# Will this change to a Trainium2 kernel pass its check?

The kernel runs 3 model parts in a row (falcon3, mt5d, qwen306) on the 8 cores of one Trainium2 chip. It is written with Tile and Bass and kept as a source tree under src/, which a build step joins into one file. The check builds it, runs it in the instruction-level simulator with the race detector on, and compares the outputs with a reference. The source before the change passes.

## The change

~~~diff
--- a/src/mt5d/attention.py
+++ b/src/mt5d/attention.py
@@ -70,5 +70,5 @@
     k.V.wait(k.A.up(k.act.activation(inv, inv, ACT.Exp, scale=-1.0)), full)
     p.mix_in = k.V.up(k.dve.tensor_tensor(p.mix[:, lo:lo + n], mix, inv, ALU.mult))
 def send(k):
-    return k.x.gather(k.m.mix_all[:], k.m.mix[:], "R p f -> S p R f", late=True)
+    k.x.gather(k.m.mix_all[:], k.m.mix[:], "R p f -> S p R f")
 
--- a/src/mt5d/cross.py
+++ b/src/mt5d/cross.py
@@ -1,6 +1,6 @@
 from src.common import norms, softmax
 from src.common.kernel import ACT, ALU, X, ds
-from src.mt5d import attention, memory, out
+from src.mt5d import attention, out
 from src.mt5d.config import DIM, GROUPS, HALVES, OWN, SCALE
 PARTS = (((0, 1), 0, 6), ((2, 3), 0, 6), ((4, 5), 0, 6), (tuple(range(6)), 6, 2))
 BANKS = (0, 1, 2, 7)
@@ -109,14 +109,11 @@
     read, factor = norms.power(k, p.small[:, R + 1:R + 2], k.bank[5][:, 0:1], DIM, sums(k, 1, k.bank[5], [late, factor]))
     k.P.wait(q_in, read, kept[2])
     ready.append(shifted(k, 2, reduced(k, 2, scores(k, 2)), factor))
-    values = memory.values(k, 6, 0, 4)
     own(k, kept)
     done = [exps(k, g, ready[g]) for g in range(3)]
     turn = lambda g: attention.turned(k, p.cp[g], p.cpT[g], [(g, 0, k.V, k.dve.tensor_copy)] + [(3 + g, 2, k.A, k.act.copy)] * (g == 2), done[g])
     weigh = lambda g: attention.weighed(k, g, p.cv, p.cpT[g], 640, turns[g])
-    turns = [turn(0)]
-    memory.take_values(k, 6, 0, 4, values, k.V, k.dve.tensor_copy)
-    turns.append(turn(1))
+    turns = [turn(0), turn(1)]
     k.P.wait(*p.cv_in)
     weighs = [weigh(0)]
     turns.append(turn(2))
--- a/src/mt5d/load.py
+++ b/src/mt5d/load.py
@@ -24,10 +24,9 @@
     for i, name in enumerate("qkv"):
         head_columns(k, name)
         beside(i)
+def cross_attention(k):
+    memory_columns(k, "ck")
+    memory_columns(k, "cv")
+    head_columns(k, "cq")
     plain(k, "wo", "w_o")
-def cross_attention(k):
-    memory(k)
-    memory_columns(k, "ck")
-    head_columns(k, "cq")
-    memory_columns(k, "cv")
 
--- a/src/schedule.py
+++ b/src/schedule.py
@@ -65,7 +65,9 @@
         down.first(k)
         down.product(k, (4, 5))
         m_load.self_attention(k, lambda i: load.down(k, 1, 4, ((0,), (1,), (2, 3))[i]))
-        load.down(k, 2, 4)
+        k.w.hold(p.bank_free[0], p.bank_free[1])
+        k.w.depth = 4
+        m_load.memory(k)
     down.send(k)
 def mt5d(k):
     p = k.m
@@ -84,21 +86,19 @@
         down.product(k, (9,))
     qkv.send_factors(k)
     with Section(k):
-        down.product(k, (7, 10))
+        memory.turn(k, range(5), (4, 5, 6, 7, 4))
     with Section(k):
         m_attention.run(k)
-    mix = m_attention.send(k)
+    m_attention.send(k)
     with Section(k):
         qkv.gained(k, ("wcq",), "mt5d_g_c")
         cross.residual(k)
-        memory.turn(k, range(5), (3, 4, 5, 6, 3))
         memory.keys(k, (4, 5))
-        memory.take_values(k, 6, 4, 5, memory.values(k, 6, 4, 5), k.V, k.dve.tensor_copy)
+        memory.take_values(k, 6, 0, 4, memory.values(k, 6, 0, 4), k.A, k.act.copy)
+        memory.take_values(k, 3, 4, 5, memory.values(k, 3, 4, 5), k.V, k.dve.tensor_copy)
         reduce.copy(k)
         q_attention.zeros(k)
         q_qkv.gains(k)
-    k.x.arrive(mix, block=True)
-    down.send_rest(k, 0, 160)
     with Section(k):
         cross.run(k)
         k.w.hold(p.mix_arrived)
@@ -107,44 +107,47 @@
         m_load.paired(k, "gate", "w_gate")
         m_load.paired(k, "up", "w_up")
         m_load.plain(k, "down", "w_down")
+        load.down(k, 2, 4)
         q_load.keys(k, 4, 8)
         k.w.hold(p.wo_free)
         q_load.front(k, "q")
         out.parts(k, "wco", (0, 1, 2, 5))
     out.send(k)
     with Section(k):
-        k.turner.run(k, 7, (4, 6, 7))
-        down.product(k, (11, 12))
+        k.turner.run(k, 6, (4, 6, 7))
+        down.product(k, (7, 10, 11))
     with Section(k):
         out.take(k, 5, p.x[:])
         p.norm.begin(p.x[:], "mt5d_g_m", p.x_in, p.h)
-        down.product(k, (13,), by_dve=True)
+        down.product(k, (12,), by_dve=True)
     qkv.send(k, p.h)
     with Section(k):
         k.w.hold(p.norm.factors(k.bank[6]))
         q_load.front(k, "kv")
         q_load.values(k, 0, 2)
         tables(k, GELU)
-        down.product(k, (14, 15))
+        down.product(k, (13, 14))
     qkv.send_factors(k)
-    with Section(k):
-        k.turner.run(k, 6, (4, 5, 7))
-    with Section(k):
-        m_ffn.run(k)
+    down.send_rest(k, 0, 192)
+    with Section(k):
+        k.turner.run(k, 7, (4, 5, 7))
+    with Section(k):
+        k.w.hold(m_ffn.run(k))
+        q_load.values(k, 2, 4)
     m_ffn.send_next(k)
     out.send(k)
 def qwen306(k):
     p = k.q
     with Section(k):
         tables(k, LN_EXP)
-        k.turner.run(k, 3, (4, 5, 6))
-    down.send_rest(k, 160, 368)
+        k.turner.run(k, 3, (0, 1, 2))
+        down.product(k, (15,))
+    down.send_rest(k, 192, 368)
     with Section(k):
         q_qkv.take_x(k, 4)
         k.w.hold(p.x_arrived)
-        q_load.values(k, 2, 8)
+        q_load.values(k, 4, 8)
         q_load.rest(k)
-        q_load.plain(k, "down", "w_down")
         warm(k, 7, 4)
         q_qkv.run(k, 4, 5, 6, 3)
         warm(k, 7, 5)
@@ -155,6 +158,8 @@
         q_ffn.parts(k, p.wo, p.mix, 2, 2, p.part[0], p.mix_in, p.w_in["wo"])
     q_ffn.send(k, p.sum1, p.part[0])
     with Section(k):
+        k.w.hold_sent(p.part[0])
+        q_load.plain(k, "down", "w_down")
         reduce.rows(k, (5, 6), reduce.take(k, 1, y0))
         m_reduce.run(k, (3, 4))
     y0_in = reduce.send(k)
~~~

## Review

The diff reorders src/schedule.py most heavily, moving memory loads, down.product calls and send_rest. What does the source before the change do in src/schedule.py, lines 1 to 80, and what stands around the first hunk?

~~~text
$ cat -n src/schedule.py | sed -n '1,80p'
1	from src.common.consts import Consts
2	from src.common.exchange import Exchange
3	from src.common.kernel import Kernel
4	from src.common.lines import Section
5	from src.common.norms import Columns
6	from src.common.warm import warm
7	from src.falcon3 import attention, down, ffn, front, load, plan, reduce, wo
8	from src.mt5d import attention as m_attention, config as m_config, cross, ffn as m_ffn, load as m_load, memory, out, plan as m_plan, qkv, reduce as m_reduce
9	from src.qwen306 import attention as q_attention, cache, config as q_config, ffn as q_ffn, load as q_load, plan as q_plan, qkv as q_qkv
10	LN_EXP, SILU, GELU = "natural_log_exp_and_others", "silu_and_others", "gelu_apprx_tanh_and_others"
11	def tables(k, name):
12	    k.act.preload_act_table_set(name)
13	def falcon3(k):
14	    p = k.f
15	    with Section(k):
16	        tables(k, LN_EXP)
17	        k.w.depth = 6
18	        load.x(k)
19	        k.c.make(k)
20	        load.gain(k)
21	        load.turn_rows(k)
22	        k.c.load(k)
23	        k.rank = k.pool.partition_id()
24	        load.own_x(k)
25	        k.c.load_core(k)
26	        load.qkv(k)
27	        k.sp_rank = k.sp.partition_id()
28	        k.head = k.sp_rank % m_config.ACTIVE
29	        load.wo(k)
30	        load.gate_up(k, 0, "gate")
31	        k.c.make_rest(k)
32	        front.run(k)
33	    attention.send(k, 0)
34	    with Section(k):
35	        attention.second(k)
36	    attention.send(k, 1)
37	    with Section(k):
38	        k.c.turn_cols(k, k.bank[6])
39	        front.own_x(k)
40	        warm(k, 4, 11)
41	    for t in range(2):
42	        with Section(k):
43	            if t == 0:
44	                k.w.hold_sent(p.mix[1])
45	                load.gate_up(k, 0, "up", 0, 1)
46	            wo.run(k, t)
47	        wo.send(k, t)
48	    with Section(k):
49	        wo.squares(k)
50	        wo.residual(k)
51	        warm(k, 4, 14)
52	    wo.send_squares(k)
53	    wo.send_residual(k)
54	    with Section(k):
55	        k.w.hold_sent(p.x1g[1])
56	        k.w.depth = 4
57	        load.gate_up(k, 0, "up", 1, 2)
58	        load.gate_up(k, 1)
59	        ffn.start(k)
60	        for group in (2, 3):
61	            load.gate_up(k, group)
62	        load.down(k, 0, 4)
63	        k.w.depth = 6
64	        ffn.finish(k, lambda: tables(k, SILU))
65	        down.first(k)
66	        down.product(k, (4, 5))
67	        m_load.self_attention(k, lambda i: load.down(k, 1, 4, ((0,), (1,), (2, 3))[i]))
68	        load.down(k, 2, 4)
69	    down.send(k)
70	def mt5d(k):
71	    p = k.m
72	    with Section(k):
73	        qkv.gained(k, ("wq", "wk", "wv"), "mt5d_g_a")
74	        down.others(k, 6)
75	        down.product(k, (6,))
76	    with Section(k):
77	        tables(k, LN_EXP)
78	        p.norm.square(p.y0[:], reduce.add_up(k, 4))
79	        down.product(k, (8,), by_dve=True)
80	    qkv.send(k, p.y0)
~~~

Lines 62, 67 and 68 load the down weights before the mt5d part, and the change moves load.down(k, 2, 4) away from line 68. What is the order of holds, loads and products in src/schedule.py, lines 80 to 159?

~~~text
$ cat -n src/schedule.py | sed -n '80,159p'
80	    qkv.send(k, p.y0)
81	    with Section(k):
82	        k.w.hold(p.norm.factors(k.bank[5]))
83	        m_load.cross_attention(k)
84	        down.product(k, (9,))
85	    qkv.send_factors(k)
86	    with Section(k):
87	        down.product(k, (7, 10))
88	    with Section(k):
89	        m_attention.run(k)
90	    mix = m_attention.send(k)
91	    with Section(k):
92	        qkv.gained(k, ("wcq",), "mt5d_g_c")
93	        cross.residual(k)
94	        memory.turn(k, range(5), (3, 4, 5, 6, 3))
95	        memory.keys(k, (4, 5))
96	        memory.take_values(k, 6, 4, 5, memory.values(k, 6, 4, 5), k.V, k.dve.tensor_copy)
97	        reduce.copy(k)
98	        q_attention.zeros(k)
99	        q_qkv.gains(k)
100	    k.x.arrive(mix, block=True)
101	    down.send_rest(k, 0, 160)
102	    with Section(k):
103	        cross.run(k)
104	        k.w.hold(p.mix_arrived)
105	        m_load.head_rows(k, "co")
106	        q_load.keys(k, 0, 4)
107	        m_load.paired(k, "gate", "w_gate")
108	        m_load.paired(k, "up", "w_up")
109	        m_load.plain(k, "down", "w_down")
110	        q_load.keys(k, 4, 8)
111	        k.w.hold(p.wo_free)
112	        q_load.front(k, "q")
113	        out.parts(k, "wco", (0, 1, 2, 5))
114	    out.send(k)
115	    with Section(k):
116	        k.turner.run(k, 7, (4, 6, 7))
117	        down.product(k, (11, 12))
118	    with Section(k):
119	        out.take(k, 5, p.x[:])
120	        p.norm.begin(p.x[:], "mt5d_g_m", p.x_in, p.h)
121	        down.product(k, (13,), by_dve=True)
122	    qkv.send(k, p.h)
123	    with Section(k):
124	        k.w.hold(p.norm.factors(k.bank[6]))
125	        q_load.front(k, "kv")
126	        q_load.values(k, 0, 2)
127	        tables(k, GELU)
128	        down.product(k, (14, 15))
129	    qkv.send_factors(k)
130	    with Section(k):
131	        k.turner.run(k, 6, (4, 5, 7))
132	    with Section(k):
133	        m_ffn.run(k)
134	    m_ffn.send_next(k)
135	    out.send(k)
136	def qwen306(k):
137	    p = k.q
138	    with Section(k):
139	        tables(k, LN_EXP)
140	        k.turner.run(k, 3, (4, 5, 6))
141	    down.send_rest(k, 160, 368)
142	    with Section(k):
143	        q_qkv.take_x(k, 4)
144	        k.w.hold(p.x_arrived)
145	        q_load.values(k, 2, 8)
146	        q_load.rest(k)
147	        q_load.plain(k, "down", "w_down")
148	        warm(k, 7, 4)
149	        q_qkv.run(k, 4, 5, 6, 3)
150	        warm(k, 7, 5)
151	        q_attention.scores(k, 4, 5, 6)
152	        y0 = reduce.sums(k, 1)
153	        q_attention.turned(k, 4, 5, 6)
154	        q_attention.mixed(k, 4)
155	        q_ffn.parts(k, p.wo, p.mix, 2, 2, p.part[0], p.mix_in, p.w_in["wo"])
156	    q_ffn.send(k, p.sum1, p.part[0])
157	    with Section(k):
158	        reduce.rows(k, (5, 6), reduce.take(k, 1, y0))
159	        m_reduce.run(k, (3, 4))
~~~

These lines show the old order: products 7 and 10 ran before m_attention.run, and send_rest(0, 160) stood at line 101. The change moves these calls of down. In src/falcon3/down.py, what does each product write, and what does send_rest send?

~~~text
$ cat -n src/falcon3/down.py | sed -n '1,80p'
1	from src.common.tokens import pairs
2	from src.falcon3.config import DOWN, MT5
3	def move(k, i, b, full, by_dve=False):
4	    p = k.f
5	    line, copy = (k.V, k.dve.tensor_copy) if i % 2 or by_dve else (k.A, k.act.copy)
6	    line.wait(full)
7	    for at, n in ((0, 24), (24, 8)) if i >= MT5 else ((0, 24),):
8	        src = b[:, 8 * at:8 * at + 8 * n].rearrange("p (s n) -> p s n", s=8)
9	        last = copy(p.part[1][:, :, 32 * (i - MT5) + at:32 * (i - MT5) + at + n] if i >= MT5 else p.part[0][:, :, 24 * i:24 * i + 24], src)
10	    p.bank_free[i % 4] = line.up(last)
11	def matmul(k, i, j):
12	    p, n = k.f, 256 if i >= MT5 else 192
13	    part = next(g for g in range(3) if i < DOWN[g + 1])
14	    k.P.wait(p.hid_in[j], p.down_in[part][j])
15	    return k.pe.matmul(k.bank[i % 4][:, 0:n], p.down[part][:, j, pairs(i - DOWN[part])], p.hid[:, j, 0:n], start=j == 0, stop=j == 7)
16	def others(k, bank):
17	    p, b = k.f, k.bank[bank]
18	    for i in range(MT5):
19	        for j in range(8):
20	            mm = k.pe.matmul(b[:, 64 * i:64 * i + 64], p.down[0][:, j, pairs(i)], p.hid[:, j, 192:256], start=i == 0 and j == 0, stop=j == 7,
21	                             skip_group_check=True)
22	    k.A.wait(k.P.up(mm))
23	    out = p.part[1][:, :, 320:368].rearrange("p s (i n) -> p s i n", i=MT5)
24	    k.A.up(k.act.copy(out, b[:, 0:384].rearrange("p (i s n) -> p s i n", i=MT5, s=8)))
25	def first(k):
26	    p = k.f
27	    k.P.wait(*(p.bank_free[i] for i in range(4)))
28	    for j in range(8):
29	        for i in range(4):
30	            mm = matmul(k, i, j)
31	            if j == 7:
32	                move(k, i, k.bank[i], k.P.up(mm))
33	def product(k, tiles, by_dve=False):
34	    p = k.f
35	    for i in tiles:
36	        k.P.wait(p.bank_free[i % 4])
37	        for j in range(8):
38	            mm = matmul(k, i, j)
39	        move(k, i, k.bank[i % 4], k.P.up(mm), by_dve)
40	def send(k):
41	    k.x.scatter(k.f.part_in[0][:], k.f.part[0][:], "R p S f -> S p R f")
42	def send_rest(k, lo, hi):
43	    k.x.scatter(k.f.part_in[1][:, :, lo:hi], k.f.part[1][:, :, lo:hi], "R p S f -> S p R f")
~~~

In src/falcon3/down.py, tile i uses bank i % 4; from MT5 (a name imported there) up it writes part[1] from column 32 * (i - MT5) on, and send_rest scatters a column range. The weight parts are chosen by DOWN. Where are DOWN, MT5, down_in, the p.down tiles, part_in and bank_free set in src/?

~~~text
$ grep -rnE 'DOWN\b|\bMT5 =|down_in|\.down\b ?=|part_in|bank_free|def hold|hold_sent|k\.w\.depth|wo_free|part_sent|mix_arrived|memory_columns|\bcv_in|\bmem_in\b' src
src/schedule.py:17:        k.w.depth = 6
src/schedule.py:44:                k.w.hold_sent(p.mix[1])
src/schedule.py:55:        k.w.hold_sent(p.x1g[1])
src/schedule.py:56:        k.w.depth = 4
src/schedule.py:63:        k.w.depth = 6
src/schedule.py:104:        k.w.hold(p.mix_arrived)
src/schedule.py:111:        k.w.hold(p.wo_free)
src/schedule.py:190:    into = (*f.mix_all, *f.x1_all, f.ssq_all, f.x1_own, *f.part_in, m.h_all, m.r_all, m.mix_all, m.part_in, m.next_in, q.sum1, q.sum2)
src/qwen306/plan.py:20:        self.down = A.take("q_down", [128, 3, 1024], BF16, late)
src/common/stages.py:1:F_FRONT, F_ATT, F_WO, F_WO2, F_FFN, F_FFN2, F_DOWN, F_DOWN2 = range(8)
src/common/stream.py:19:    def hold(self, *marks):
src/common/stream.py:21:    def hold_sent(self, tensor):
src/mt5d/reduce.py:7:    k.V.wait(added(k, b[:, 0:144], lambda s: p.part_in[:, s, :]))
src/mt5d/cross.py:79:    p.mix_arrived = full[0]
src/mt5d/cross.py:91:    p.wo_free = full = k.P.up(product(3, (3, 4, 5), 48))
src/mt5d/cross.py:120:    k.P.wait(*p.cv_in)
src/mt5d/plan.py:2:from src.common.stages import F_DOWN, F_DOWN2, F_FFN, F_FFN2, F_FRONT, M_CO, M_CROSS, M_FFN, M_MID, M_OUT, M_QKV, M_SELF, Q_ATT, Q_QKV
src/mt5d/plan.py:8:        self.mem = A.take("m_mem", [128, 5, 768], BF16, (F_DOWN, M_CROSS))
src/mt5d/plan.py:9:        self.memT = A.take("m_memT", [128, 6, 640], BF16, (F_DOWN, M_CROSS))
src/mt5d/plan.py:24:        self.down = B.take("m_down", [128, 2, 768], BF16, (F_FFN2, M_FFN))
src/mt5d/plan.py:28:        self.part_in = B.take("m_part_in", [128, 8, 144], BF16, (M_SELF, Q_ATT))
src/mt5d/plan.py:50:        self.memT_in, self.cv_in = [], []
src/mt5d/memory.py:35:    p.cv_in.append(line.up(copy(p.cv[:, lo:hi, :], k.bank[bank][:, 0:128 * (hi - lo)].rearrange("p (t n) -> p t n", n=128))))
src/mt5d/load.py:19:def memory_columns(k, name):
src/mt5d/load.py:30:    memory_columns(k, "ck")
src/mt5d/load.py:32:    memory_columns(k, "cv")
src/mt5d/out.py:29:    k.x.scatter(k.m.part_in[:], k.m.part[:].rearrange("p s i n -> p s (i n)"), "R p S f -> S p R f")
src/mt5d/out.py:32:    k.V.wait(added(k, k.bank[bank][:, 0:144], lambda s: p.part_in[:, s, :]))
src/falcon3/down.py:2:from src.falcon3.config import DOWN, MT5
src/falcon3/down.py:10:    p.bank_free[i % 4] = line.up(last)
src/falcon3/down.py:13:    part = next(g for g in range(3) if i < DOWN[g + 1])
src/falcon3/down.py:14:    k.P.wait(p.hid_in[j], p.down_in[part][j])
src/falcon3/down.py:15:    return k.pe.matmul(k.bank[i % 4][:, 0:n], p.down[part][:, j, pairs(i - DOWN[part])], p.hid[:, j, 0:n], start=j == 0, stop=j == 7)
src/falcon3/down.py:27:    k.P.wait(*(p.bank_free[i] for i in range(4)))
src/falcon3/down.py:36:        k.P.wait(p.bank_free[i % 4])
src/falcon3/down.py:41:    k.x.scatter(k.f.part_in[0][:], k.f.part[0][:], "R p S f -> S p R f")
src/falcon3/down.py:43:    k.x.scatter(k.f.part_in[1][:, :, lo:hi], k.f.part[1][:, :, lo:hi], "R p S f -> S p R f")
src/falcon3/reduce.py:6:    k.V.wait(added(k, b[:, 0:144], lambda s: p.part_in[0][:, s, :], x1(k)[:, 0:MT5, 0:24]))
src/falcon3/reduce.py:12:    added(k, b[:, 0:320], lambda s: p.part_in[1][:, s, 0:320], x1(k)[:, MT5:OUT, :])
src/falcon3/reduce.py:13:    return added(k, b[:, 320:368], lambda s: p.part_in[1][:, s, 320:368], x1(k)[:, 0:MT5, 24:32], first=False)
(55 lines in all)
~~~

src/falcon3/down.py shows the banks and columns of each tile but not where the weights lie. The diff moves load.down(k, 2, 4), imported in src/schedule.py line 7 beside plan. Where in src/falcon3/plan.py are the falcon3 tiles placed?

~~~text
$ cat -n src/falcon3/plan.py | sed -n '1,70p'
1	from src.common.arena import BF16, F32
2	from src.falcon3.config import DOWN
3	from src.common.stages import F_ATT, F_DOWN, F_FFN, F_FFN2, F_FRONT, F_WO, F_WO2, M_CO, M_FFN, M_MID, M_OUT, M_QKV, M_SELF, Q_FFN, Q_OUT
4	EARLY = (F_FRONT, F_FRONT)
5	class Plan:
6	    def __init__(self, a):
7	        self.ffn_in = {}
8	        A = a.region("A")
9	        self.x_rows = A.take("f_x_rows", [128, 2, 2048], BF16, EARLY)
10	        self.xT = A.take("f_xT", [128, 16, 256], BF16, EARLY)
11	        self.wq, self.wk, self.wv = (A.take(f"f_w{n}", [128, 16, 256], BF16, EARLY) for n in "qkv")
12	        self.wo = A.take("f_wo", [128, 16, 256], BF16, (F_FRONT, F_WO2))
13	        B = a.region("B0"), a.region("B1")
14	        self.gate, self.up = ([r.take(f"f_{n}{g}", [128, 4, 1024], BF16, (F_FRONT, F_FFN)) for g in range(4)] for r, n in zip(B, ("gate", "up")))
15	        C = a.region("C")
16	        self.down_in = [[], [], []]
17	        self.down = [C.take(f"f_down{i}", [128, 8, 128 * (DOWN[i + 1] - DOWN[i])], BF16, (F_FFN, M_CO)) for i in range(3)]
18	        self.x_gained = a.region("C").take("f_x_gained", [128, 2, 256], F32, (F_FRONT, F_WO2))
19	        E = a.region("E")
20	        self.mix_all = [E.take(f"f_mix_all{t}", [128, 8, 256], BF16, (F_ATT, F_WO2)) for t in range(2)]
21	        self.x1_all = [E.take(f"f_x1_all{t}", [128, 8, 256], BF16, (F_WO, F_FFN2)) for t in range(2)]
22	        self.x1_own = E.take("f_x1_own", [128, 8, 64], BF16, (F_WO2, Q_FFN))
23	        self.ssq_all = E.take("f_ssq_all", [8, 256], F32, (F_WO, F_FFN))
24	        self.part_in = [a.region(r, at).take(f"f_part_in{i}", [128, 8, n], BF16, live) for i, (r, at, n, live) in enumerate((
25	            ("E", 0, 144, (F_DOWN, M_QKV)), ("A", 40, 368, (M_CO, Q_FFN))))]
26	        self.part = [a.region("E", 8 + 2.25 * i).take(f"f_part{i}", [128, 8, n], BF16, (F_DOWN, last)) for i, (n, last) in enumerate((
27	            (144, M_SELF), (368, Q_FFN)))]
28	        self.junk = a.region("E", 8).take("f_junk", [128, 2048], BF16, EARLY)
29	        S = a.region("S", 0, 8)
30	        self.q, self.k, self.v = (S.take(f"f_{n}", [128, 2, 256], BF16, (F_FRONT, F_ATT)) for n in "qkv")
31	        self.mix = [S.take(f"f_mix{t}", [128, 256], BF16, (F_ATT, F_WO2)) for t in range(2)]
32	        self.x_ownT = S.take("f_x_ownT", [128, 2, 256], BF16, (F_FRONT, F_WO2))
33	        self.rbc = S.take("f_rbc", [128, 256], F32, (F_FRONT, F_FFN2))
34	        self.small = S.take("f_small", [128, 16], F32, (F_FRONT, F_FFN))
35	        F = a.region("S", 8, 9)
36	        self.t1, self.t2 = (F.take(f"f_t{i}", [128, 2, 256], F32, EARLY) for i in (1, 2))
37	        self.tables = F.take("f_tables", [128, 2, 256], F32, EARLY)
38	        self.cos_rows, self.sin_rows = (F.take(f"f_{n}_rows", [128, 2, 128], BF16, EARLY) for n in ("cos", "sin"))
39	        self.diag = F.take("f_diag", [128, 2, 128], F32, EARLY)
40	        self.gain, self.gain_raw = F.take("f_gain", [128, 16], F32, EARLY), F.take("f_gain_raw", [128, 16], BF16, EARLY)
41	        W = a.region("S", 8, 8)
42	        self.x1f = [W.take(f"f_x1f{t}", [128, 2, 128], F32, (F_WO, F_FFN)) for t in range(2)]
43	        self.x1g = [W.take(f"f_x1g{t}", [128, 256], BF16, (F_WO, F_FFN)) for t in range(2)]
44	        self.sq = [W.take(f"f_sq{t}", [128, 256], BF16, (F_WO, F_WO2)) for t in range(2)]
45	        self.x1b = W.take("f_x1b", [128, 8, 64], BF16, (F_WO, F_FFN))
46	        self.ssq = W.take("f_ssq", [1, 256], F32, (F_WO, F_FFN))
47	        self.diag2 = W.take("f_diag2", [128, 2, 128], F32, (F_WO, F_FFN))
48	        T = a.region("S", 17, 4)
49	        self.p = [T.take(f"f_p{t}", [128, 256], BF16, (F_ATT, F_ATT)) for t in range(2)]
50	        self.pT = [T.take(f"f_pT{t}", [128, 2, 128], BF16, (F_ATT, F_ATT)) for t in range(2)]
51	        self.plain = a.region("S", 20).take("f_plain", [128, 2, 256], BF16, EARLY)
52	        self.x_own = a.region("S", 19).take("f_x_own", [128, 2, 256], BF16, (F_FRONT, F_ATT))
53	        self.hid = a.region("S", 0).take("f_hid", [128, 8, 256], BF16, (F_FFN, M_CO))
54	        self.act = [a.region("S", 4 + 3 * t).take(f"f_act{t}", [128, 256], F32, (F_FFN, F_FFN2)) for t in range(2)]
55	        self.glu = [a.region("S", 16 + 2 * t).take(f"f_glu{t}", [128, 2, 256], F32, (F_FFN, F_FFN2)) for t in range(2)]
56	        Y = a.region("S", 8, 5)
57	        self.y0T = Y.take("f_y0T", [128, 16, 32], BF16, (F_DOWN, Q_OUT))
58	        self.y0r = Y.take("f_y0r", [32, 2048], BF16, (M_OUT, Q_OUT))
~~~

In src/falcon3/plan.py f_down lies in region C, f_hid at S 0 with an end at stage M_CO, and f_part_in1 at A 40 from M_CO; src/falcon3/down.py keeps no wait against later tenants. Which mt5d tiles of src/mt5d/plan.py share regions A, C, E and S with them?

~~~text
$ cat -n src/mt5d/plan.py | sed -n '1,60p'
1	from src.common.arena import BF16, F32
2	from src.common.stages import F_DOWN, F_DOWN2, F_FFN, F_FFN2, F_FRONT, M_CO, M_CROSS, M_FFN, M_MID, M_OUT, M_QKV, M_SELF, Q_ATT, Q_QKV
3	from src.mt5d.config import KEYS
4	class Plan:
5	    def __init__(self, a):
6	        self.w_in = {}
7	        A = a.region("A", 24, 15)
8	        self.mem = A.take("m_mem", [128, 5, 768], BF16, (F_DOWN, M_CROSS))
9	        self.memT = A.take("m_memT", [128, 6, 640], BF16, (F_DOWN, M_CROSS))
10	        A = a.region("A")
11	        self.wo = A.take("m_wo", [128, 6, 768], BF16, (F_FFN, M_CROSS))
12	        self.xs = A.take("m_xs", [128, 6, 192], F32, (M_MID, M_CROSS))
13	        self.xsq = a.region("A", 45.75).take("m_xsq", [128, 6, 192], BF16, (M_MID, M_CROSS))
14	        self.xh = a.region("E", 8).take("m_xh", [128, 6, 192], BF16, (M_MID, M_CROSS))
15	        D = a.region("D")
16	        for n in ("wck", "wcv", "wq", "wk", "wv", "wcq"):
17	            setattr(self, n, D.take("m_" + n, [128, 6, 128], BF16, (F_FRONT, M_CROSS)))
18	        self.wco = D.take("m_wco", [128, 768], BF16, (F_FRONT, M_CO))
19	        self.ck = D.take("m_ck", [128, 640], BF16, (F_FRONT, M_CROSS))
20	        self.cv = D.take("m_cv", [128, 5, 128], BF16, (F_FRONT, M_CROSS))
21	        B = a.region("B0")
22	        self.gate = B.take("m_gate", [128, 6, 256], BF16, (F_FFN2, M_FFN))
23	        self.up = B.take("m_up", [128, 6, 256], BF16, (F_FFN2, M_FFN))
24	        self.down = B.take("m_down", [128, 2, 768], BF16, (F_FFN2, M_FFN))
25	        self.h_all = B.take("m_h_all", [128, 8, 144], BF16, (M_QKV, M_FFN))
26	        self.r_all = B.take("m_r_all", [128, 8, 24], F32, (M_QKV, M_FFN))
27	        self.mix_all = B.take("m_mix_all", [128, 8, 192], BF16, (M_SELF, M_CROSS))
28	        self.part_in = B.take("m_part_in", [128, 8, 144], BF16, (M_SELF, Q_ATT))
29	        self.next_in = B.take("m_next_in", [128, 8, 96], BF16, (M_FFN, Q_QKV))
30	        self.part = B.take("m_part", [128, 8, 6, 24], BF16, (M_SELF, Q_ATT))
31	        self.next = B.take("m_next", [128, 6, 16], BF16, (M_FFN, Q_ATT))
32	        self.hid = B.take("m_hid", [128, 2, 192], BF16, (M_FFN, M_FFN))
33	        self.l_g, self.l_act = B.take("m_l_g", [128, 64], F32, (M_FFN, M_FFN)), B.take("m_l_act", [128, 32], F32, (M_FFN, M_FFN))
34	        self.l_hid = B.take("m_l_hid", [128, 2, 16], BF16, (M_FFN, M_FFN))
35	        self.g = [B.take(f"m_g{i}", [128, 2, 192], F32, (M_FFN, M_FFN)) for i in range(2)]
36	        self.act = [B.take(f"m_act{i}", [128, 192], F32, (M_FFN, M_FFN)) for i in range(2)]
37	        self.y1T = B.take("m_y1T", [128, 6, 24], BF16, (M_OUT, Q_ATT))
38	        self.y1r = B.take("m_y1r", [24, 768], BF16, (M_OUT, Q_ATT))
39	        S = a.region("S", 4, 4)
40	        live = (F_DOWN2, Q_ATT)
41	        self.y0 = S.take("m_y0", [128, 6, 24], BF16, live)
42	        self.x = S.take("m_x", [128, 6, 24], F32, live)
43	        self.h = S.take("m_h", [128, 6, 24], BF16, live)
44	        self.sq = S.take("m_sq", [128, 6, 24], BF16, live)
45	        self.r = S.take("m_r", [128, 24], F32, live)
46	        self.small = S.take("m_small", [128, 16], F32, live)
47	        self.qk = S.take("m_qk", [128, 2, 192], BF16, live)
48	        self.mix = S.take("m_mix", [128, 192], BF16, live)
49	        self.inv = S.take("m_inv", [128, 192], F32, live)
50	        self.memT_in, self.cv_in = [], []
51	        S = a.region("S", 13, 8)
52	        self.vT = S.take("m_vT", [128, 192], BF16, (M_QKV, M_SELF))
53	        self.v = S.take("m_v", [128, 2, 128], BF16, (M_QKV, M_SELF))
54	        self.p = [S.take(f"m_p{g}", [128, n], BF16, (M_SELF, M_SELF)) for g, n in enumerate(KEYS)]
55	        self.pT = [S.take(f"m_pT{g}", [128, -(-n // 128), 128], BF16, (M_SELF, M_SELF)) for g, n in enumerate(KEYS)]
56	        S = a.region("S", 13, 8)
57	        self.cp = [S.take(f"m_cp{g}", [128, 640], BF16, (M_CROSS, M_CROSS)) for g in range(3)]
58	        self.cpT = [S.take(f"m_cpT{g}", [128, 5, 128], BF16, (M_CROSS, M_CROSS)) for g in range(3)]
~~~

src/falcon3/plan.py has part_in[1] at A 40 and f_down in region C. Which qwen306 tiles of src/qwen306/plan.py, loaded in the hunks by q_load.values, q_load.keys and q_load.plain, are placed over those bytes?

~~~text
$ cat -n src/qwen306/plan.py | sed -n '1,60p'
1	from src.common.arena import BF16, F32
2	from src.common.stages import F_FFN2, M_CO, M_FFN, Q_ATT, Q_FFN, Q_OUT, Q_QKV
3	class Plan:
4	    def __init__(self, a):
5	        self.w_in = {}
6	        B = a.region("B1")
7	        self.v_past, self.k_rows = ([B.take(f"q_{n}{h}", [128, 2, 4, 128], BF16, (F_FFN2 + 1, last)) for h in range(8)]
8	                                    for n, last in (("v_past", Q_ATT), ("k_rows", Q_QKV)))
9	        self.kT = a.region("A", 24).take("q_kT", [128, 16, 512], BF16, (M_CO, Q_ATT))
10	        C = a.region("C")
11	        self.gate, self.up = (C.take("q_" + n, [128, 8, 384], BF16, (M_FFN, Q_FFN)) for n in ("gate", "up"))
12	        self.sum1 = a.region("X").take("q_sum1", [128, 8, 128], BF16, (M_CO, Q_OUT))
13	        self.sum2 = a.region("B0", 29.5).take("q_sum2", [128, 8, 128], BF16, (M_CO, Q_OUT))
14	        A = a.region("A")
15	        late = (M_CO, Q_OUT)
16	        self.wq = A.take("q_wq", [128, 8, 256], BF16, late)
17	        self.wk = A.take("q_wk", [128, 8, 128], BF16, late)
18	        self.wv = A.take("q_wv", [128, 8, 128], BF16, late)
19	        self.wo = A.take("q_wo", [128, 2, 1024], BF16, late)
20	        self.down = A.take("q_down", [128, 3, 1024], BF16, late)
21	        E = a.region("E", 0, 8)
22	        live = (M_CO, Q_OUT)
23	        self.qpad = E.take("q_qpad", [128, 16, 32], BF16, live)
24	        self.qrow = E.take("q_qrow", [128, 4, 32], BF16, live)
25	        self.x = E.take("q_x", [128, 8, 16], F32, live)
26	        self.x0 = E.take("q_x0", [128, 8, 16], BF16, live)
27	        self.h = E.take("q_h", [128, 8, 16], BF16, live)
28	        self.sq = E.take("q_sq", [128, 8, 16], BF16, live)
29	        self.r = E.take("q_r", [128, 16], F32, live)
30	        self.col = E.take("q_col", [16, 1], F32, live)
31	        self.u, self.usq, self.ur, self.t, self.gain, self.gain_cos = (
32	            E.take("q_" + n, [128, 48], F32, live) for n in ("u", "usq", "ur", "t", "gain", "gain_cos"))
33	        self.inv = E.take("q_inv", [128, 32], F32, live)
34	        self.k = E.take("q_k", [128, 16], BF16, live)
35	        self.v = E.take("q_v", [16, 128], BF16, live)
36	        self.s2 = E.take("q_s2", [128, 16], F32, live)
37	        self.small = E.take("q_small", [128, 8], F32, live)
38	        self.p = E.take("q_p", [128, 528], BF16, live)
39	        self.pT = E.take("q_pT", [128, 5, 32], BF16, live)
40	        self.mix = E.take("q_mix", [128, 2, 16], BF16, live)
41	        self.part = [E.take(f"q_part{i}", [128, 128], BF16, live) for i in range(2)]
42	        self.g = E.take("q_g", [128, 2, 48], F32, live)
43	        self.act = E.take("q_act", [128, 48], F32, live)
44	        self.hid = E.take("q_hid", [128, 3, 16], BF16, live)
45	        S = a.region("S", 13, 5)
46	        self.y2T = S.take("q_y2T", [128, 8, 16], BF16, (Q_FFN, Q_OUT))
47	        self.y2r = S.take("q_y2r", [16, 1024], BF16, (Q_FFN, Q_OUT))
~~~

By the printed sizes q_down and q_kT lie in region A, and part_in[1] at A 40 has no m_mem or m_memT over it. The exchange counts without late=True and arrive, queue depth 4, the banks of products 10 to 15 and the late f_down2 are open. In src/common/exchange.py, named by schedule.py line 2, what do gather, late, arrive and scatter count and wait for?

~~~text
$ cat -n src/common/exchange.py | sed -n '1,80p'
1	from concourse import mybir
2	from concourse.libnrt import ArmIdentity, get_dma_mask_from_physical
3	ARMS = 128
4	def core_of(arm, rank):
5	    first = int(arm) - int(arm) % 8
6	    chip = [ArmIdentity(first + q, n=ARMS) for q in range(8)]
7	    return next(a.pa for a in chip if a.logical % 8 == rank)
8	def route(arm, source, target):
9	    return get_dma_mask_from_physical(core_of(arm, source).phys, core_of(arm, target).phys)
10	class Exchange:
11	    def __init__(self, k, sems, shared):
12	        self.tc = k.tc
13	        self.block = k.tc.collective(replica_groups=[list(range(8))], sems=sems, shared_outs=shared)
14	        self.cc = self.block.__enter__()
15	        self.free = list(self.cc.sems)
16	    def send(self, dst, src, late, **pattern):
17	        sem = self.free.pop(0)
18	        arrival = sem, self.cc.remote_dma_broadcast_einops(dst, src, remote_sem=sem, **pattern), dst
19	        if late:
20	            return arrival
21	        self.arrive(arrival)
22	    def arrive(self, arrival, block=False):
23	        sem, inc, dst = arrival
24	        self.cc.wait_inc(sem, inc, acquire=[dst], block_collective=block)
25	    def gather(self, dst, src, pattern, late=False):
26	        return self.send(dst, src, late, repeat=pattern)
27	    def scatter(self, dst, src, pattern):
28	        self.send(dst, src, False, rearrange=pattern)
29	    def to_first(self, dst, slot, src):
30	        sem = self.free.pop(0)
31	        for arm in self.tc.SwitchCoreId([mybir.EngineType.Pool], n=ARMS):
32	            rank, target = arm.logical % 8, core_of(arm, 0)
33	            self.cc.remote_dma(slot(rank), src, remote_sem=sem, pid=target.pnc, routing_id=target.rid,
34	                               dma_engine_mask=route(arm, rank, 0))
35	        return sem, dst
36	    def first_has(self, *arrivals):
37	        for arm in self.tc.SwitchCoreId([mybir.EngineType.Pool], n=ARMS):
38	            if arm.logical % 8 == 0:
39	                for sem, dst in arrivals:
40	                    self.cc.wait_inc(sem, sum(route(arm, r, 0).bit_count() for r in range(8)), acquire=[dst])
41	    def close(self):
42	        self.block.__exit__(None, None, None)
~~~

src/common/exchange.py gives each send its own semaphore and acquires dst, so dropping late leaves no shared count. Product 15 on bank 3 now runs after m_ffn.run (schedule hunk, down.py line 36 waits for bank_free alone). Which banks does src/mt5d/ffn.py use, who reads them, and does run return a mark?

~~~text
$ cat -n src/mt5d/ffn.py | sed -n '1,80p'
1	from src.common.kernel import ACT, ALU
2	from src.common.tokens import pairs
3	from src.mt5d import qkv
4	def products(k, m):
5	    p = k.m
6	    for i, w in enumerate((p.gate, p.up)):
7	        full = qkv.product(k, w[:, :, 128 * m:128 * m + 128], k.bank[m], 192 * i)
8	    return full
9	def unit(k, m, full):
10	    p = k.m
11	    k.A.wait(qkv.factored(k, p.g[m][:], k.bank[m], 2, full))
12	    return k.A.up(k.act.activation(p.act[m][:], p.g[m][:, 0, :], ACT.Gelu_apprx_tanh))
13	def run(k):
14	    p, b, o = k.m, k.bank[2], k.bank[7]
15	    k.P.wait(*p.w_in["gate"], *p.w_in["up"])
16	    h = p.h_all[:, 0, :].rearrange("p (i n) -> p i n", i=6)
17	    for n, w in enumerate(t[:, :, 128 * m:128 * m + 128] for t in (p.gate, p.up) for m in range(2)):
18	        for j in range(6):
19	            mm = k.pe.matmul(b[:, 16 * n:16 * n + 16], w[:, j, :], h[:, j, 0:16], start=n == 0 and j == 0, stop=j == 5, skip_group_check=True)
20	    k.V.wait(k.P.up(mm))
21	    r = p.r_all[:, 0, 0:16].unsqueeze(1).to_broadcast([128, 4, 16])
22	    four = "p (i n) -> p i n"
23	    k.A.wait(k.V.up(k.dve.tensor_tensor(p.l_g[:].rearrange(four, i=4), b[:, 0:64].rearrange(four, i=4), r, ALU.mult)))
24	    k.V.wait(k.A.up(k.act.activation(p.l_act[:], p.l_g[:, 0:32], ACT.Gelu_apprx_tanh)))
25	    hid = k.V.up(k.dve.tensor_tensor(p.l_hid[:].rearrange("p m n -> p (m n)"), p.l_act[:], p.l_g[:, 32:64], ALU.mult))
26	    full = products(k, 0)
27	    k.P.wait(hid, *p.w_in["down"])
28	    for j in range(2):
29	        for i in range(6):
30	            mm = k.pe.matmul(o[:, 16 * i:16 * i + 16], p.down[:, j, pairs(i)], p.l_hid[:, j, :], start=i == 0 and j == 0, stop=j == 1,
31	                             skip_group_check=True)
32	    k.V.wait(k.P.up(mm))
33	    out = k.V.up(k.dve.scalar_tensor_tensor(p.next[:], p.x[:, :, 0:16], k.c.core[:, 1:2], o[:, 0:96].rearrange("p (i n) -> p i n", i=6), ALU.mult, ALU.add))
34	    acts = [unit(k, 0, full)]
35	    acts.append(unit(k, 1, products(k, 1)))
36	    for m in range(2):
37	        k.V.wait(acts[m])
38	        hid = k.V.up(k.dve.tensor_tensor(p.hid[:, m, :], p.act[m][:], p.g[m][:, 1, :], ALU.mult))
39	    k.P.wait(hid)
40	    for u in range(3):
41	        b = k.bank[4 + u]
42	        for i in (2 * u, 2 * u + 1):
43	            for j in range(2):
44	                mm = k.pe.matmul(b[:, 192 * (i % 2):192 * (i % 2) + 192], p.down[:, j, pairs(i)], p.hid[:, j, :],
45	                                 start=i % 2 == 0 and j == 0, stop=j == 1, skip_group_check=True)
46	        full = k.P.up(mm)
47	        line, copy = (k.V, k.dve.tensor_copy) if u == 1 else (k.A, k.act.copy)
48	        line.wait(full)
49	        for i in range(2):
50	            part = copy(p.part[:, :, 2 * u + i, :], b[:, 192 * i:192 * i + 192].rearrange("p (s n) -> p s n", s=8))
51	        line.up(part)
52	    return out
53	def send_next(k):
54	    k.x.gather(k.m.next_in[:], k.m.next[:].rearrange("p i n -> p (i n)"), "R p f -> S p R f")
~~~

m_ffn.run writes banks 2, 7, 0, 1, 4, 5, 6 and returns the mark out; it does not touch bank 3, so product 15 is clear of it. m_ffn.run waits for no mark of tile 14 on bank 2. What does Section in src/common/lines.py order at its ends, and what do up and wait count?

~~~text
$ cat -n src/common/lines.py | sed -n '1,75p'
1	class Counter:
2	    def __init__(self, k, name):
3	        self.k, self.sem, self.n, self.base, self.clocks = k, k.tc.alloc_semaphore(name), 0, 0, {}
4	        k.counters.append(self)
5	    def up(self, ins, by=1, line=None):
6	        ins.then_inc(self.sem, by)
7	        self.n += by
8	        self.clocks[self.n] = dict(line.seen)
9	        return self, self.n
10	def implies(mark, other):
11	    (who, n), (c, m) = mark, other
12	    return n >= m if who is c else who.clocks[n].get(c, 0) >= m
13	class Line(Counter):
14	    def __init__(self, k, eng, name):
15	        super().__init__(k, name)
16	        self.eng, self.seen, self.name, self.open = eng, {}, name, set()
17	    def up(self, ins):
18	        mark = super().up(ins, 1, self)
19	        for touched in self.open:
20	            self.k.section.touch(mark, *touched)
21	        self.open = set()
22	        return mark
23	    def wait(self, *marks):
24	        for m in marks:
25	            if m is None:
26	                continue
27	            who, n = m
28	            if n > who.base and n > self.seen.get(who, 0):
29	                self.eng.wait_ge(who.sem, n - who.base)
30	                for c, v in (*who.clocks[n].items(), (who, n)):
31	                    self.seen[c] = max(v, self.seen.get(c, 0))
32	class Engine:
33	    def __init__(self, line):
34	        self.line = line
35	    def __getattr__(self, name):
36	        method, line = getattr(self.line.eng, name), self.line
37	        def call(*args, **kw):
38	            named = (("out" if i == 0 else "", a) for i, a in enumerate(args))
39	            for key, a in (*named, *kw.items()):
40	                if hasattr(a, "tensor"):
41	                    line.open.add((a.tensor.name, key in ("out", "accum_out")))
42	            return method(*args, **kw)
43	        return call
44	class Section:
45	    def __init__(self, k):
46	        self.k, self.done, self.last = k, {}, {}
47	    def __enter__(self):
48	        for c in self.k.counters:
49	            c.base = c.n
50	        self.body = self.k.tc.tile_critical(done=self.done)
51	        self.body.__enter__()
52	        self.k.section = self
53	        return self
54	    def touch(self, mark, name, writes):
55	        who, n = mark
56	        self.last.setdefault((name, writes), {})[who] = n
57	    def marks(self, name):
58	        found = dict(self.last.get((name, True), {}))
59	        if not (found and name in self.k.arena.constants):
60	            for who, n in self.last.get((name, False), {}).items():
61	                found[who] = max(n, found.get(who, 0))
62	        found = list(found.items())
63	        return [m for m in found if not any(implies(o, m) for o in found if o is not m)]
64	    def __exit__(self, *exc):
65	        if exc[0] is None:
66	            for c in self.k.counters:
67	                if c.n > c.base:
68	                    self.done[c.sem, c.n - c.base] = []
69	                assert not getattr(c, "open", None), f"{c.name}: no mark behind the uses of {c.open}"
70	            for name in dict.fromkeys(name for name, _ in self.last):
71	                for who, n in self.marks(name):
72	                    self.done.setdefault((who.sem, n - who.base), []).append(self.k.arena.tensors[name][:])
73	        self.k.section = None
74	        return self.body.__exit__(*exc)
~~~

Section keeps the last marks of each touched tensor for tile_critical, and Line.wait skips marks of earlier sections, so likely only banks shared inside one section lack Tile's help; the count stays per section. In src/mt5d/memory.py, what do turn, keys, values and take_values wait for?

~~~text
$ cat -n src/mt5d/memory.py | sed -n '1,40p'
1	from src.common.arena import BF16
2	def turn(k, tiles, banks):
3	    p, c, free = k.m, k.c, {}
4	    k.P.wait(*p.w_in["mem"])
5	    for t, bank in zip(tiles, banks):
6	        b = k.bank[bank].bitcast(BF16)
7	        k.P.wait(free.get(bank))
8	        for j in range(6):
9	            full = k.pe.transpose(b[:, 128 * j:128 * j + 128], p.mem[:, t, j::6], c.ident[:])
10	        line, copy = (k.A, k.act.copy) if t % 2 else (k.V, k.dve.tensor_copy)
11	        line.wait(k.P.up(full))
12	        free[bank] = line.up(copy(p.memT[:, :, 128 * t:128 * t + 128], b[:, 0:768].rearrange("p (j n) -> p j n", j=6)))
13	        p.memT_in.append(free[bank])
14	def keys(k, banks):
15	    p = k.m
16	    k.P.wait(*p.memT_in, *p.w_in["wck"])
17	    for bank, lo, hi, line, copy in ((banks[0], 0, 512, k.V, k.dve.tensor_copy), (banks[1], 512, 640, k.A, k.act.copy)):
18	        b = k.bank[bank]
19	        for j in range(6):
20	            mm = k.pe.matmul(b[:, 0:hi - lo], p.wck[:, j, :], p.memT[:, j, lo:hi], start=j == 0, stop=j == 5)
21	        line.wait(k.P.up(mm))
22	        line.up(copy(p.ck[:, lo:hi], b[:, 0:hi - lo]))
23	def values(k, bank, lo, hi, at=0):
24	    p, b = k.m, k.bank[bank]
25	    k.P.wait(*p.memT_in, *p.w_in["wcv"])
26	    for t in range(lo, hi):
27	        c = at + 128 * (t - lo)
28	        for j in range(6):
29	            mm = k.pe.matmul(b[:, c:c + 128], p.memT[:, j, 128 * t:128 * t + 128], p.wcv[:, j, :], start=t == lo and j == 0, stop=j == 5,
30	                             skip_group_check=True)
31	    return k.P.up(mm)
32	def take_values(k, bank, lo, hi, full, line, copy):
33	    p = k.m
34	    line.wait(full)
35	    p.cv_in.append(line.up(copy(p.cv[:, lo:hi, :], k.bank[bank][:, 0:128 * (hi - lo)].rearrange("p (t n) -> p t n", n=128))))
~~~

src/mt5d/cross.py loses the values product and its vector copy, which may have carried order for other banks. In src/mt5d/cross.py, which banks do residual, own, product and run use, and which marks does the tensor engine wait for?

~~~text
$ cat -n src/mt5d/cross.py | sed -n '6,85p'
6	BANKS = (0, 1, 2, 7)
7	R, MINUS = 12, 14
8	def part(i):
9	    tiles, core, n = PARTS[i]
10	    return slice(tiles[0], tiles[-1] + 1), slice(24 * core, 24 * core + 24 * n)
11	def residual(k):
12	    for (tiles, core, n), bank in zip(PARTS, BANKS):
13	        for i in tiles:
14	            at = 24 * n * (i - tiles[0])
15	            mm = k.pe.matmul(k.bank[bank][:, at:at + 24 * n].rearrange("p (r n) -> p r n", r=n), k.c.ident[:],
16	                             k.m.h_all[:, core:core + n, 24 * i:24 * i + 24], start=i == tiles[0], stop=False, skip_group_check=True)
17	    k.P.up(mm)
18	def product_of(k, i):
19	    tiles, _, n = PARTS[i]
20	    return k.bank[BANKS[i]][:, 0:24 * n * len(tiles)].rearrange("p (i n) -> p i n", n=24 * n)
21	def stream(k, i, full):
22	    k.A.wait(full)
23	    return k.A.up(k.act.copy(k.m.xh[(slice(None), *part(i))], product_of(k, i)))
24	def keep(k, i, after):
25	    k.V.wait(after)
26	    return k.V.up(k.dve.tensor_copy(k.m.xs[(slice(None), *part(i))], product_of(k, i)))
27	def squares(k, i, h_in):
28	    at = (slice(None), *part(i))
29	    k.A.wait(h_in)
30	    return k.A.up(k.act.activation(k.m.xsq[at], k.m.xh[at], ACT.Square))
31	def own(k, after):
32	    k.G.wait(*after)
33	    k.m.x_in = k.G.up(k.pool.tensor_copy(k.m.x[:], k.m.xs[:, :, ds(k.rank * OWN, OWN)]))
34	def q(k, t, bank, tiles):
35	    p = k.m
36	    lo, n = HALVES[t]
37	    for j in tiles:
38	        mm = k.pe.matmul(bank[:, 0:n], p.wcq[:, j, :], p.xh[:, j, lo:lo + n], start=j == 0, stop=j == 5)
39	    return mm
40	def sums(k, t, bank, after):
41	    p = k.m
42	    lo, n = HALVES[t]
43	    k.P.wait(*after)
44	    for row in range(0, 128, n):
45	        for j in range(6):
46	            mm = k.pe.matmul(bank[row:row + n, 0:1], p.xsq[:, j, lo:lo + n], k.c.ones[:, 0:1], start=j == 0, stop=j == 5)
47	    return k.P.up(mm)
48	def scores(k, g):
49	    p = k.m
50	    for head, token, n, row in GROUPS[g]:
51	        half = slice(64 * head, 64 * head + 64)
52	        for bank, lo, hi in ((g, 0, 512), (3 + g, 512, 640)):
53	            mm = k.pe.matmul(k.bank[bank][row:row + n, 0:hi - lo], p.qk[half, 0, token:token + n], p.ck[half, lo:hi], start=True, stop=True)
54	    return k.P.up(mm)
55	def reduced(k, g, full):
56	    p = k.m
57	    k.V.wait(full)
58	    k.dve.reduce_max(p.small[:, g:g + 1], k.bank[g][:], X)
59	    return k.V.up(k.dve.reduce_max(p.small[:, 3 + g:4 + g], k.bank[3 + g][:, 0:128], X))
60	def shifted(k, g, last, factor):
61	    p = k.m
62	    m, m2, r, minus = (p.small[:, i:i + 1] for i in (g, 3 + g, R + g // 2, MINUS + g // 2))
63	    if g != 1:
64	        k.V.wait(factor)
65	        last = k.V.up(k.dve.tensor_scalar(minus, r, -1.0, None, ALU.mult))
66	    k.V.wait(last)
67	    return k.V.up(k.dve.scalar_tensor_tensor(m, m, m2, minus, ALU.max, ALU.mult))
68	def exps(k, g, ready):
69	    p = k.m
70	    m, scale = (p.small[:, i:i + 1] for i in (g, R + g // 2))
71	    softmax.exps(k, p.cp[g][:, 0:512], k.bank[g][:], m, scale, ready)
72	    return softmax.exps(k, p.cp[g][:, 512:640], k.bank[3 + g][:, 0:128], m, scale, ready)
73	def run(k):
74	    p = k.m
75	    mix, w = p.mix_all, p.wo
76	    product = lambda i, tiles, n: out.product(k, out.side_by_side(k.bank[BANKS[i]], n, PARTS[i][0][0]), w, mix, tiles, 24 * PARTS[i][1], n, first=False)
77	    k.P.wait(*p.w_in["wo"], *p.w_in["wcq"])
78	    full = [k.P.up(product(u, PARTS[u][0], 144)) for u in range(3)]
79	    p.mix_arrived = full[0]
80	    h_in, kept, sq = [], [], []
81	    for u in range(3):
82	        h_in.append(stream(k, u, full[u]))
83	        kept.append(keep(k, u, h_in[u]))
84	        if u < 2:
85	            sq.append(squares(k, u, h_in[u]))
~~~

src/mt5d/cross.py lines 11 to 17 start sums in banks 0, 1, 2 and 7, and src/mt5d/memory.py shows waits on per-bank copies in turn. The moved values use banks 6 and 3, the keys 4 and 5, so the sums stay whole. The limits of DOWN, the queue depth in stream.py and cross.py from line 86 on were not read and remain open. Does the changed kernel pass the check?

## Verdict

1. The change moves the memory load, turn and value products earlier, tiles 7, 10, 12, 13 and 15 and f_down2 later, and drops the late arrival of mix_all.
2. Sums of cross.residual (cross.py:11-17) live in banks 0, 1, 2, 7 until cross.run. The turn on bank 7 stands in a section before it; keys use 4 and 5, values 6 and 3 (memory.py:14-35). Bank 4 is reused behind free[bank] (memory.py:7).
3. send_rest(0, 192) carries tiles 6 to 11, since down.py:9 puts tile i at 32 * (i - 6), where MT5 is likely 6 by the offsets in plan.py. Tiles 7, 10, 11 are called in the third section before it, and tile 15 before the second send. Only MT5 is left open here.
4. Tile 11 reuses bank 3 after tile 7 behind bank_free (down.py:36). m_ffn.run does not use bank 3, and sections carry the marks of touched tensors (lines.py:64-72); that Tile waits on them is likely.
5. Each send pops its own semaphore and acquires dst (exchange.py:16-24), so no count is shared.
6. part_in[1] starts at A 40; m_mem and m_memT end at 39, q_kT at 40, so a later remote write harms none of these.
7. Open are DOWN[2], which must exceed 9 for tiles 8 and 9, queue depth 4 and hold_sent in stream.py, and cross.py after line 85. These likely hold.

Forecast: passes.

## The check

~~~text
tile_stack_falcon3_mt5d_qwen306.py: 41 modules, 1878 lines
Relative error of output 0 in the simulator: 4.505e-03
Relative error of output 1 in the simulator: 7.318e-03
Relative error of output 2 in the simulator: 7.252e-03
1 passed
~~~

## What the pass rests on

The kernel passed, with largest relative error 7.318e-03. The pass may rest on the order of memory.turn on bank 7 before cross.residual, which starts its sums there. In src/mt5d/out.py, does product with first=False add to what the bank holds?

~~~text
$ cat -n src/mt5d/out.py | sed -n '1,40p'
1	from src.common.kernel import ACT, ALU
2	from src.common.products import added
3	from src.common.tokens import pairs
4	def product(k, out, w, mix, tiles, lo, n, first=True):
5	    for i in tiles:
6	        for c in range(6):
7	            mm = k.pe.matmul(out(i), w[:, c, pairs(i)], mix[:, c, lo:lo + n], start=first and i == tiles[0] and c == 0, stop=c == 5,
8	                             skip_group_check=True)
9	    return mm
10	def side_by_side(bank, n, first=0):
11	    return lambda i: bank[:, n * (i - first):n * (i - first) + n]
12	def parts(k, name, banks):
13	    p, last = k.m, {}
14	    w, flag = getattr(p, name), k.c.core[:, 0:1]
15	    k.P.wait(p.mix_in, *p.w_in[name])
16	    for tiles, bank, line in zip(((0, 1), (2, 3), (4,), (5,)), banks, (k.V, k.A, k.V, k.A)):
17	        for i in tiles:
18	            mm = k.pe.matmul(k.bank[bank][:, 192 * (i % 2):192 * (i % 2) + 192], w[:, pairs(i)], p.mix[:], start=i == tiles[0], stop=True,
19	                             skip_group_check=True)
20	        line.wait(k.P.up(mm))
21	        for i in tiles:
22	            out, src = p.part[:, :, i, :], k.bank[bank][:, 192 * (i % 2):192 * (i % 2) + 192].rearrange("p (s n) -> p s n", s=8)
23	            if line is k.V:
24	                last[line] = k.V.up(k.dve.tensor_scalar(out, src, flag, None, ALU.mult))
25	            else:
26	                last[line] = k.A.up(k.act.activation(out, src, ACT.Copy, scale=flag))
27	    return last.values()
28	def send(k):
29	    k.x.scatter(k.m.part_in[:], k.m.part[:].rearrange("p s i n -> p s (i n)"), "R p S f -> S p R f")
30	def take(k, bank, x):
31	    p = k.m
32	    k.V.wait(added(k, k.bank[bank][:, 0:144], lambda s: p.part_in[:, s, :]))
33	    p.x_in = k.V.up(k.dve.tensor_tensor(p.x[:], k.bank[bank][:, 0:144].rearrange("p (i n) -> p i n", i=6), x, ALU.add))
~~~

In src/schedule.py, which lines stand at the section of memory.turn and at cross.residual now?

~~~text
$ cat -n src/schedule.py | sed -n '80,135p'
80	        p.norm.square(p.y0[:], reduce.add_up(k, 4))
81	        down.product(k, (8,), by_dve=True)
82	    qkv.send(k, p.y0)
83	    with Section(k):
84	        k.w.hold(p.norm.factors(k.bank[5]))
85	        m_load.cross_attention(k)
86	        down.product(k, (9,))
87	    qkv.send_factors(k)
88	    with Section(k):
89	        memory.turn(k, range(5), (4, 5, 6, 7, 4))
90	    with Section(k):
91	        m_attention.run(k)
92	    m_attention.send(k)
93	    with Section(k):
94	        qkv.gained(k, ("wcq",), "mt5d_g_c")
95	        cross.residual(k)
96	        memory.keys(k, (4, 5))
97	        memory.take_values(k, 6, 0, 4, memory.values(k, 6, 0, 4), k.A, k.act.copy)
98	        memory.take_values(k, 3, 4, 5, memory.values(k, 3, 4, 5), k.V, k.dve.tensor_copy)
99	        reduce.copy(k)
100	        q_attention.zeros(k)
101	        q_qkv.gains(k)
102	    with Section(k):
103	        cross.run(k)
104	        k.w.hold(p.mix_arrived)
105	        m_load.head_rows(k, "co")
106	        q_load.keys(k, 0, 4)
107	        m_load.paired(k, "gate", "w_gate")
108	        m_load.paired(k, "up", "w_up")
109	        m_load.plain(k, "down", "w_down")
110	        load.down(k, 2, 4)
111	        q_load.keys(k, 4, 8)
112	        k.w.hold(p.wo_free)
113	        q_load.front(k, "q")
114	        out.parts(k, "wco", (0, 1, 2, 5))
115	    out.send(k)
116	    with Section(k):
117	        k.turner.run(k, 6, (4, 6, 7))
118	        down.product(k, (7, 10, 11))
119	    with Section(k):
120	        out.take(k, 5, p.x[:])
121	        p.norm.begin(p.x[:], "mt5d_g_m", p.x_in, p.h)
122	        down.product(k, (12,), by_dve=True)
123	    qkv.send(k, p.h)
124	    with Section(k):
125	        k.w.hold(p.norm.factors(k.bank[6]))
126	        q_load.front(k, "kv")
127	        q_load.values(k, 0, 2)
128	        tables(k, GELU)
129	        down.product(k, (13, 14))
130	    qkv.send_factors(k)
131	    down.send_rest(k, 0, 192)
132	    with Section(k):
133	        k.turner.run(k, 7, (4, 5, 7))
134	    with Section(k):
135	        k.w.hold(m_ffn.run(k))
~~~

out.product with first=False starts no new sum and adds to the sums that cross.residual started in the bank; memory.turn stands at src/schedule.py:89, before cross.residual at line 95. Line 89 gives tile 3 to bank 7. Does the kernel fail if the turn comes after the residual, with nothing else changed?

The order of memory.turn with bank 7 (src/schedule.py:89) before cross.residual (line 95) guards the residual sums in bank 7. cross.residual starts these sums with h_all of cores 6 and 7 (PARTS and BANKS in src/mt5d/cross.py), and cross.run adds the output product with first=False. Once the turn comes after, the transposes of tile 3 overwrite them on the same tensor engine, so no race should open. The kernel should then give wrong values for the mt5d tokens of these two cores.

~~~diff
--- a/src/schedule.py
+++ b/src/schedule.py
@@ -86,13 +86,12 @@
         down.product(k, (9,))
     qkv.send_factors(k)
     with Section(k):
-        memory.turn(k, range(5), (4, 5, 6, 7, 4))
-    with Section(k):
         m_attention.run(k)
     m_attention.send(k)
     with Section(k):
         qkv.gained(k, ("wcq",), "mt5d_g_c")
         cross.residual(k)
+        memory.turn(k, range(5), (4, 5, 6, 7, 4))
         memory.keys(k, (4, 5))
         memory.take_values(k, 6, 0, 4, memory.values(k, 6, 0, 4), k.A, k.act.copy)
         memory.take_values(k, 3, 4, 5, memory.values(k, 3, 4, 5), k.V, k.dve.tensor_copy)
~~~

The build should pass and no race should be reported; the comparison should fail with wrong values, a relative error of output 1 far above 7.318e-03, while output 0 should stay near 4.505e-03.

~~~text
tile_stack_falcon3_mt5d_qwen306.py: 41 modules, 1877 lines
Relative error of output 0 in the simulator: 4.505e-03
Relative error of output 1 in the simulator: 4.447e-01
Relative error of output 2 in the simulator: 7.252e-03
E   AssertionError: relative error 4.447371e-01 > 2e-2 in output 1
E   assert 0.44473708578986343 < 0.02
1 failed
~~~

## Why

In src/mt5d/cross.py, cross.residual starts sums of h_all in banks 0, 1, 2 and 7, and cross.run adds the output product to them with first=False. The change gives memory.turn bank 7 for tile 3, but moves the turn into a section ahead of cross.residual in src/schedule.py; the keys and values after the residual use banks 4, 5, 6 and 3. With only the turn moved behind the residual, and so also behind m_attention.run, output 1 rose from 7.318e-03 to 4.447e-01; outputs 0 and 2 kept their errors. The late f_down2 load, the moved products and the exchange without late=True were not isolated. In these runs, the turn through bank 7 failed between residual and cross.run and held before the residual, while the original turn after the residual held with banks 3 to 6.

Read before the verdict: src/schedule.py:1-80, src/schedule.py:80-159, src/falcon3/down.py:1-80, src/falcon3/plan.py:1-70, src/mt5d/plan.py:1-60, src/qwen306/plan.py:1-60, src/common/exchange.py:1-80, src/mt5d/ffn.py:1-80, src/common/lines.py:1-75, src/mt5d/memory.py:1-40, src/mt5d/cross.py:6-85.
